# Will this change to a Trainium2 kernel pass its check?

The kernel runs 3 model parts in a row (unet, mamba780, pythia1b) on the 8 cores of one Trainium2 chip. It is written with Tile and Bass and kept as a source tree under src/, which a build step joins into one file. The check builds it, runs it in the instruction-level simulator with the race detector on, and compares the outputs with a reference. The source before the change passes.

## The change

~~~diff
--- a/src/common/tables.py
+++ b/src/common/tables.py
@@ -1,4 +1,4 @@
-SILU, EXP_LN, EXP, GELU = "silu_and_others", "natural_log_exp_and_others", "exp_and_others", "gelu_apprx_tanh_and_others"
+SILU, EXP_LN, EXP, SQRT, GELU = "silu_and_others", "natural_log_exp_and_others", "exp_and_others", "sqrt_and_others", "gelu_apprx_tanh_and_others"
 def load_table(k, name):
     k.act.preload_act_table_set(name)
 
--- a/src/mamba/output.py
+++ b/src/mamba/output.py
@@ -1,4 +1,4 @@
-from src.common.kernel import ALU, AXIS, BF
+from src.common.kernel import ACT, ALU, AXIS, BF
 from src.common.stream import RING, TURN, ring
 from src.mamba.config import EPS, INNER, LAST
 from src.mamba.plan import L_O
@@ -67,13 +67,14 @@
     pe.matmul(bank_s[:, 0:LAST], s["ones_f"][0:LAST, :], s["dgs"][:]).then_inc(k.sem("mo.pe24"), 1)
     v.wait_ge(k.sem("mo.pe24"), 3)
     v.tensor_scalar(s["rsb"][:], bank_s[:, 0:LAST], 1.0 / INNER, EPS, ALU.mult, ALU.add).then_inc(dv, 1)
-    k.pool.wait_ge(dv, 3)
-    k.pool.tensor_tensor(s["rsb"][:], s["rsb"][:], s["neghalf"][:, 0:LAST], ALU.pow).then_inc(k.sem("mo.pool24"), 1)
-    squares_scale(k)
-    v.wait_ge(k.sem("mo.pool24"), 1)
+    k.act.wait_ge(dv, 3)
+    k.act.activation(s["rsb"][:], s["rsb"][:], ACT.Sqrt).then_inc(k.sem("mo.rs"), 1)
+    v.wait_ge(k.sem("mo.rs"), 1)
+    v.reciprocal(s["rsb"][:], s["rsb"][:]).then_inc(dv, 1)
+    v.wait_ge(dv, 4)
     y = bank[:, 0 : 12 * LAST].rearrange("p (c t) -> p c t", t=LAST)
     v.tensor_tensor(s["xf"][:], y, s["rsb"][:].unsqueeze(1).to_broadcast([128, 12, LAST]), ALU.mult).then_inc(dv, 1)
-    v.wait_ge(dv, 4)
+    v.wait_ge(dv, 5)
     v.wait_ge(k.sem("mo.x"), 4)
     v.tensor_tensor(s["xT"][:, 0:12], s["xf"][:], s["xres"][:], ALU.add).then_inc(dv, 1)
 
--- a/src/pythia/norm.py
+++ b/src/pythia/norm.py
@@ -1,4 +1,4 @@
-from src.common.kernel import ALU
+from src.common.kernel import ACT, ALU
 from src.pythia.config import CH, CHUNKS, EPS, OWN, TOK
 def total(k, src, out):
     order = [*range(OWN), *range(CHUNKS - OWN)]
@@ -8,9 +8,9 @@
 def normalize(k, bank):
     s, v, pe, dv = k.sb, k.dve, k.pe, k.sem("pn.dv")
     x, xf, shape = s["xT"][:, 0:OWN], s["xf"], [128, OWN, TOK]
-    pe.wait_ge(k.sem("mo.dv24"), 5)
+    pe.wait_ge(k.sem("mo.dv24"), 6)
     total(k, x, bank[:, 0:TOK])
-    k.act.wait_ge(k.sem("mo.dv24"), 5)
+    k.act.wait_ge(k.sem("mo.dv24"), 6)
     k.act.copy(s["xT"][:, OWN:CHUNKS], s["xT"][:, 0 : CHUNKS - OWN]).then_inc(k.sem("pn.ac"), 1)
     v.wait_ge(k.sem("pn.pe"), 1)
     v.tensor_scalar(s["lnm"][:], bank[:, 0:TOK], 1.0 / CH, None, ALU.mult).then_inc(dv, 1)
@@ -22,15 +22,17 @@
     total(k, s["xsq"], bank[:, TOK : 2 * TOK])
     v.wait_ge(k.sem("pn.pe"), 2)
     v.tensor_scalar(s["lnr"][:], bank[:, TOK : 2 * TOK], 1.0 / CH, EPS, ALU.mult, ALU.add).then_inc(dv, 1)
-    k.pool.wait_ge(dv, 4)
-    k.pool.tensor_tensor(s["lnr"][:], s["lnr"][:], s["neghalf"][:, 0:TOK], ALU.pow).then_inc(k.sem("pn.pool"), 1)
-    v.wait_ge(k.sem("pn.pool"), 1)
+    k.act.wait_ge(dv, 4)
+    k.act.activation(s["lnr"][:], s["lnr"][:], ACT.Sqrt).then_inc(k.sem("pn.ac"), 1)
+    v.wait_ge(k.sem("pn.ac"), 2)
+    v.reciprocal(s["lnr"][:], s["lnr"][:]).then_inc(dv, 1)
+    v.wait_ge(dv, 5)
     v.tensor_tensor(s["xh"][:], xf[:], s["lnr"][:].unsqueeze(1).to_broadcast(shape), ALU.mult).then_inc(dv, 1)
 def affine(k, i, out):
     s, v, done = k.sb, k.dve, k.sem(("pn.h", "pn.m")[i])
     x, t, h = s["xh"], s["pt1"], s[out]
     v.wait_ge(k.sem("pg.dv"), 4)
-    v.wait_ge(k.sem("pn.dv"), 5)
+    v.wait_ge(k.sem("pn.dv"), 6)
     if i:
         v.wait_ge(k.sem("pn.h"), 4)
     for n, (a, b) in enumerate(((0, OWN), (OWN, CHUNKS))):
--- a/src/schedule.py
+++ b/src/schedule.py
@@ -2,7 +2,7 @@
 from src.common.exchange import PIECES, arrival, on_rank0_wait, sends_done
 from src.common.kernel import BF
 from src.common.warm import warm
-from src.common.tables import EXP, GELU, SILU, load_table
+from src.common.tables import EXP, GELU, SILU, SQRT, load_table
 from src.mamba import conv as m_conv, decay, gate, norm, output as m_output, plan as mamba, prep, proj, rows, ssd
 from src.pythia import attention as p_attention, ffn, norm as p_norm, output as p_output, plan as pythia, prep as p_prep, qkv as p_qkv
 from src.unet import attention, conv, load, output, plan as unet
@@ -17,7 +17,6 @@
     prep.masks(k)
     conv.block1(k)
     load.late_dmas(k)
-    load.vectors(k)
     k.act.wait_ge(arrival(k, 0, "B"), 16)
     prep.dmas(k)
     warm(k, 12, k.ps[7])
@@ -123,13 +122,16 @@
     p_prep.gains(k)
     warm(k, 12, k.ps[7])
     k.sp.wait_ge(k.sem("un.own"), 16)
-    k.sp.wait_ge(k.sem("mg.r24"), 64)
 def pythia_layer(k, y1):
     b = k.ps
-    load_table(k, EXP)
+    load_table(k, SQRT)
+    k.sp.wait_ge(k.sem("mo.xp"), 1)
+    k.sp.wait_ge(k.sem("mg.r24"), 64)
     stream.issue(k, pythia.L_PO, pythia.last(k))
     m_output.sum24(k, b[6], b[7])
     p_norm.normalize(k, b[7])
+    load_table(k, EXP)
+    m_output.squares_scale(k)
     rows.partial(k, 0, 2, (b[3], b[4], b[5]))
     rows.partial(k, 1, 1, (b[0], b[1], b[2]))
     k.pe.wait_ge(k.sem("mr.ev"), 3)
@@ -178,12 +180,11 @@
     y1 = k.nc.dram_tensor("y1_rows", [384, 1536], BF)
     with arena.section(k, "unet"):
         unet_layer(k)
-    with arena.section(k, "mamba", [y0]):
+    with arena.section(k, "mamba", [y0, y1]):
         mamba_layer(k, y0)
-    store(k, 0, y0)
-    with arena.section(k, "pythia", [y1]):
         pythia_layer(k, y1)
     store(k, 1, y1)
+    store(k, 0, y0)
     with arena.section(k, "rows"):
         last_rows(k)
     k.nc.sync.dma_start(out=k.outs[2], in_=k.sb["y2row"][:])
--- a/src/unet/conv.py
+++ b/src/unet/conv.py
@@ -5,7 +5,7 @@
 from src.unet.config import B1, B2, BA, CHUNKS, COL, CUT, G1, G2, GA, S1, S2, ZERO
 from src.unet import load
 from src.unet.plan import L_C1, L_C2
-def convolve(k, c, w, first, g, wide, fold):
+def convolve(k, c, w, first, g, wide, fold, between=None):
     pe, cv = k.pe, k.sem("un.cv")
     def taps(chunks, a, b, begin, end):
         for j in range(3):
@@ -22,6 +22,8 @@
     taps((8, 9), 0, 512, False, False)
     pe.wait_ge(arrival(k, c, "B"), 16)
     taps(range(8), 256, 512, False, True).then_inc(cv, 1)
+    if between:
+        between(k)
     for j in range(3):
         for ch in range(CHUNKS):
             for q in range(4):
@@ -54,7 +56,7 @@
     activate(k, 0, wide, fold, ACT.Silu)
     send(k, 0, "gA", CUT)
 def convolve1(k):
-    convolve(k, 0, k.sb["wc1"], L_C1, k.sb["gA"], k.ps[4], k.ps[5])
+    convolve(k, 0, k.sb["wc1"], L_C1, k.sb["gA"], k.ps[4], k.ps[5], load.vectors)
 def block2(k):
     vec, v, cv = k.sb["vec"], k.dve, k.sem("un.cv")
     wide, fold = k.ps[4][:], k.ps[5][:, 0:128]
~~~

## Review

The change merges the mamba and pythia arena sections, moves load.vectors, swaps pow for Sqrt and reciprocal, and moves waits. What do the lines from 80 on in src/schedule.py show about mamba_layer's end and pythia_layer?

~~~text
$ cat -n src/schedule.py | sed -n '80,159p'
80	    decay.fades(k, 4, b[7])
81	    m_conv.taps(k, 1)
82	    proj.gate(k, b[6], 2, "mn.dv", 2)
83	    gate.copy_z(k, 2, b[6])
84	    k.pool.wait_ge(k.sem("mj.pe"), 4)
85	    rows.residual(k)
86	    got = output.send_rows(k, y0)
87	    rows.repeat(k)
88	    for x in (2, 3, 4):
89	        m_conv.taps(k, x)
90	    load_table(k, SILU)
91	    for x in range(5):
92	        m_conv.activate(k, x)
93	    ssd.link(k, b[7])
94	    proj.gate(k, b[6], 1, "mg.z", 1)
95	    gate.copy_z(k, 1, b[6])
96	    ssd.turn(k)
97	    ssd.values(k)
98	    k.pe.wait_ge(k.sem("mf.ac"), 16)
99	    proj.gate(k, b[6], 0, "mg.z", 2)
100	    gate.copy_z(k, 0, b[6])
101	    gate.silu(k, 2)
102	    k.pe.wait_ge(k.sem("mf.ac"), 18)
103	    ssd.states(k, b[7], b[0])
104	    for c in (1, 0):
105	        gate.silu(k, c)
106	    ssd.inside(k, 2, b[4])
107	    ssd.carried(k, 2, b[7])
108	    gate.gate(k, 2, b[4])
109	    ssd.inside(k, 1, b[5])
110	    ssd.carried_pe(k, 1, b[0])
111	    ssd.inside(k, 0, b[3])
112	    gate.turn(k, 2, b[6])
113	    ssd.carried_dve(k, 1, b[0])
114	    m_output.partial24(k, b[7])
115	    k.pe.wait_ge(k.sem("mg.t"), 2)
116	    k.pe.wait_ge(k.sem("ms.dv"), 13)
117	    m_output.residual(k, b[4], b[6], b[0])
118	    for c, bank, out in ((1, b[5], b[1]), (0, b[3], b[2])):
119	        gate.gate(k, c, bank)
120	        gate.turn(k, c, out)
121	    on_rank0_wait(k, "un.rows", got)
122	    rows.squares_send(k)
123	    p_prep.gains(k)
124	    warm(k, 12, k.ps[7])
125	    k.sp.wait_ge(k.sem("un.own"), 16)
126	    k.sp.wait_ge(k.sem("mg.r24"), 64)
127	def pythia_layer(k, y1):
128	    b = k.ps
129	    load_table(k, EXP)
130	    stream.issue(k, pythia.L_PO, pythia.last(k))
131	    m_output.sum24(k, b[6], b[7])
132	    p_norm.normalize(k, b[7])
133	    rows.partial(k, 0, 2, (b[3], b[4], b[5]))
134	    rows.partial(k, 1, 1, (b[0], b[1], b[2]))
135	    k.pe.wait_ge(k.sem("mr.ev"), 3)
136	    rows.partial(k, 2, 0, (b[3], b[4], b[5]))
137	    p_norm.affine(k, 0, "ha")
138	    p_norm.affine(k, 1, "hm")
139	    p_output.begin(k)
140	    p_qkv.project(k, 0, b[7])
141	    k.pe.wait_ge(k.sem("mr.ev"), 6)
142	    p_qkv.project(k, 1, b[0])
143	    p_qkv.project(k, 2, b[1])
144	    p_qkv.finish(k, (b[7], b[0], b[1]), b[2])
145	    p_attention.scores(k, b[2], b[0])
146	    p_attention.softmax(k, b[0])
147	    ffn.up(k, b[6], range(0, 4))
148	    k.pe.wait_ge(k.sem("pq.dv"), 4)
149	    p_attention.turn(k, b[1], b[2])
150	    p_attention.mix(k, b[7])
151	    ffn.up(k, b[6], range(4, 8))
152	    load_table(k, GELU)
153	    ffn.gelu(k, b[6])
154	    k.pe.wait_ge(k.sem("mr.ev"), 9)
155	    rows.finish(k, (b[3], b[4], b[5]))
156	    p_output.partial(k, b[0])
157	    got = rows.send(k, y1)
158	    p_output.send(k, b[0])
159	    k.sp.wait_ge(k.sem("mo.own"), 16 * 9)
~~~

Lines 80 to 159 show that stream.issue for pythia.L_PO follows the mg.r24 wait, and that normalize precedes rows.partial. How does src/mamba/output.py define sum24 and squares_scale, and where is mo.xp?

~~~text
$ cat -n src/mamba/output.py | sed -n '1,80p'
1	from src.common.kernel import ALU, AXIS, BF
2	from src.common.stream import RING, TURN, ring
3	from src.mamba.config import EPS, INNER, LAST
4	from src.mamba.plan import L_O
5	def residual(k, bank_a, bank_b, bank_c):
6	    s, pe, a = k.sb, k.pe, k.act
7	    wide, fold, eye, x = bank_a[:].bitcast(BF), bank_b[:].bitcast(BF), s["eye_bf"], s["xrow"]
8	    for ch in range(10):
9	        dst = wide[0:LAST, 128 * ch : 128 * ch + 128] if ch < 8 else fold[0:LAST, 128 * (ch - 8) : 128 * (ch - 7)]
10	        mm = pe.transpose(dst, s["yT"][:, ch, 384 - LAST : 384], eye[:])
11	    mm.then_inc(k.sem("mo.xp"), 1)
12	    by = x[:, 0:1280].rearrange("p (r q) -> p r q", q=160)
13	    a.wait_ge(k.sem("mo.xp"), 1)
14	    a.copy(by[:, :, 0:128], wide[0:LAST, 0:1024].rearrange("p (r q) -> p r q", q=128))
15	    for h in range(2):
16	        a.copy(by[:, :, 128 + h : 160 : 2], fold[0:LAST, 128 * h : 128 * h + 128].rearrange("p (r c) -> p r c", r=8)).then_inc(k.sem("mo.x"), 1)
17	    a.wait_ge(k.sem("mo.x"), 2)
18	    a.copy(x[:, 1280:1536], x[:, 0:256]).then_inc(k.sem("mo.x"), 1)
19	    turned = bank_c[:].bitcast(BF)[:, 0 : 12 * LAST]
20	    pe.wait_ge(k.sem("mo.x"), 3)
21	    for ch in range(12):
22	        mm = pe.transpose(turned[:, LAST * ch : LAST * ch + LAST], x[:, 128 * ch : 128 * ch + 128], eye[0:LAST, 0:LAST])
23	    mm.then_inc(k.sem("mo.xp"), 1)
24	    a.wait_ge(k.sem("mo.xp"), 2)
25	    a.copy(s["xres"][:].rearrange("p c t -> p (c t)"), turned).then_inc(k.sem("mo.x"), 1)
26	def scale(k, out, sums, dv, value, pool):
27	    v = k.dve
28	    v.tensor_reduce(out, sums, AXIS.X, ALU.add).then_inc(dv, 1)
29	    v.wait_ge(dv, value - 1)
30	    v.tensor_scalar(out, out, 1.0 / INNER, EPS, ALU.mult, ALU.add).then_inc(dv, 1)
31	    k.pool.wait_ge(dv, value)
32	    k.pool.tensor_tensor(out, out, k.sb["neghalf"][0 : out.shape[0], 0 : out.shape[1]], ALU.pow).then_inc(pool, 1)
33	def partial24(k, bank):
34	    s, pe, a, p = k.sb, k.pe, k.act, k.pool
35	    pe.wait_ge(ring(k, L_O), TURN * (L_O // RING + 1))
36	    pe.wait_ge(k.sem("mg.t"), 1)
37	    for m in range(3):
38	        for n in range(3):
39	            mm = pe.matmul(bank[32 * n : 32 * n + 32, :], s["gT24"][:, m], s["wor"][:, m, 512 * n : 512 * n + 512], start=(m == 0), stop=(m == 2),
40	                           tile_position=(0, 32 * n))
41	    mm.then_inc(k.sem("mo.pe24"), 1)
42	    a.wait_ge(k.sem("mo.pe24"), 1)
43	    a.copy(s["p24"][:], bank[0:96, :]).then_inc(k.sem("mo.p24"), 1)
44	    how = dict(remote_sem=k.sem("mg.r24"), local_sem=k.sem("mg.l"))
45	    p.wait_ge(k.sem("mg.sq"), 1)
46	    p.remote_dma_broadcast_einops(s["ssg24"][:].unsqueeze(2), s["ssq"][128 - LAST : 128, 2:3], repeat="R p i -> S p R i", **how)
47	    p.wait_ge(k.sem("mo.p24"), 1)
48	    for n in range(3):
49	        dst = s["r24"][:, :, 512 * n : 512 * n + 512]
50	        p.remote_dma_broadcast_einops(dst, s["p24"][32 * n : 32 * n + LAST, :], repeat="R (h a) c -> S (R a) h c", sizes={"h": 2}, **how)
51	def squares_scale(k):
52	    k.dve.wait_ge(k.sem("mr.s"), 16)
53	    scale(k, k.sb["rs"][:], k.sb["ssg"][:].rearrange("p r i -> p i r"), k.sem("mr.dv"), 2, k.sem("mr.pool"))
54	def sum24(k, bank, bank_s):
55	    s, pe, v, dv = k.sb, k.pe, k.dve, k.sem("mo.dv24")
56	    pe.wait_ge(k.sem("mg.r24"), 64)
57	    for ch in range(12):
58	        for h in range(2):
59	            mm = pe.matmul(bank[:, LAST * ch : LAST * ch + LAST], s["r24"][:, h, 128 * ch : 128 * ch + 128], s["pick"][0:96, 32 + 24 * h : 56 + 24 * h],
60	                           start=(h == 0), stop=(h == 1))
61	    mm.then_inc(k.sem("mo.pe24"), 1)
62	    v.wait_ge(k.sem("mg.r24"), 64)
63	    v.tensor_reduce(s["rs24"][:], s["ssg24"][:], AXIS.X, ALU.add).then_inc(dv, 1)
64	    v.wait_ge(dv, 1)
65	    v.tensor_scalar(s["dgs"][:], s["eye"][0:LAST, 0:LAST], s["rs24"][:], None, ALU.mult).then_inc(dv, 1)
66	    pe.wait_ge(dv, 2)
67	    pe.matmul(bank_s[:, 0:LAST], s["ones_f"][0:LAST, :], s["dgs"][:]).then_inc(k.sem("mo.pe24"), 1)
68	    v.wait_ge(k.sem("mo.pe24"), 3)
69	    v.tensor_scalar(s["rsb"][:], bank_s[:, 0:LAST], 1.0 / INNER, EPS, ALU.mult, ALU.add).then_inc(dv, 1)
70	    k.pool.wait_ge(dv, 3)
71	    k.pool.tensor_tensor(s["rsb"][:], s["rsb"][:], s["neghalf"][:, 0:LAST], ALU.pow).then_inc(k.sem("mo.pool24"), 1)
72	    squares_scale(k)
73	    v.wait_ge(k.sem("mo.pool24"), 1)
74	    y = bank[:, 0 : 12 * LAST].rearrange("p (c t) -> p c t", t=LAST)
75	    v.tensor_tensor(s["xf"][:], y, s["rsb"][:].unsqueeze(1).to_broadcast([128, 12, LAST]), ALU.mult).then_inc(dv, 1)
76	    v.wait_ge(dv, 4)
77	    v.wait_ge(k.sem("mo.x"), 4)
78	    v.tensor_tensor(s["xT"][:, 0:12], s["xf"][:], s["xres"][:], ALU.add).then_inc(dv, 1)
~~~

What does a section do with memory and semaphores at its start and end in src/common/arena.py?

~~~text
$ cat -n src/common/arena.py | sed -n '1,80p'
1	from contextlib import contextmanager
2	from src.common.kernel import BF, F32, P
3	BASE, END = 16512, 229344
4	SIZES = dict(CONST=8192, UW=33280, UG=23040, UA=19968, MO=9216, PK=49152, MA=27648, MW=29568, YT=7680, SPARE=4960)
5	START, _at = {}, BASE
6	for _name, _size in SIZES.items():
7	    START[_name] = _at
8	    _at += _size
9	assert _at <= END, _at
10	def pack(region, byte, tensors):
11	    rows = []
12	    for name, shape, dtype in tensors:
13	        size = 2 if dtype == BF else 4
14	        for n in shape[1:]:
15	            size *= n
16	        rows.append((name, shape, dtype, region, byte))
17	        byte += (size + 31) // 32 * 32
18	    assert byte <= SIZES[region], (region, name, byte)
19	    return rows
20	def place(k, plan):
21	    for name, shape, dtype, region, byte in plan:
22	        k.sb[name] = k.nc.alloc_sbuf_tensor_at(name, list(shape), dtype, offset=START[region] + byte)
23	def banks(k):
24	    for i in range(8):
25	        k.ps[i] = k.nc.alloc_psum_tensor(f"bank{i}", [P, 512], F32)
26	@contextmanager
27	def section(k, name, dram=()):
28	    k.sb.touched, k.ps.touched, done = frozenset(), frozenset(), {}
29	    with k.tc.tile_critical(name=name, done=done):
30	        yield
31	        fins = {k.sem(f"{name}.{e}"): eng for e, eng in (("pe", k.pe), ("act", k.act), ("dve", k.dve), ("pool", k.pool), ("sp", k.sp))}
32	        tiles = [t[:] for t in (*(k.sb[n] for n in sorted(k.sb.touched)), *(k.ps[i] for i in sorted(k.ps.touched)), *dram)]
33	        for fin, eng in fins.items():
34	            eng.nop().then_inc(fin, 1)
35	            done[(fin, 1)] = tiles
~~~

arena.py lines 27 to 35 end each section with one nop per engine and list the touched tiles. Which byte offsets and regions do the pythia tiles take, and which loads are pythia.last?

~~~text
$ cat -n src/pythia/plan.py | sed -n '1,80p'
1	from src.common.arena import pack
2	from src.common.kernel import BF, F32, P
3	from src.mamba.plan import LOADS as MAMBA_LOADS
4	from src.pythia.config import CHUNKS, HEAD, NROWS, OWN, TOK, UP
5	PLAN = pack("PK", 0, [("kT", (P, 2, TOK, 128), BF), ("pwq", (P, CHUNKS, HEAD), BF), ("pwk", (P, CHUNKS, HEAD), BF), ("pwv", (P, CHUNKS, HEAD), BF),
6	                      ("vp", (P, TOK, HEAD), BF)])
7	PLAN += pack("MA", 0, [("kp", (P, TOK, HEAD), BF)])
8	PLAN += pack("UW", 0, [("wup", (P, CHUNKS, 128 * UP), BF)])
9	PLAN += [("wdown", (P, UP, 2048), BF, "MW", 0), ("pwo", (P, 2, 2048), BF, "MW", 32768)]
10	PLAN += pack("SPARE", 3712, [("prow", (NROWS, 128), BF), ("pcol", (P, NROWS), F32), ("rot", (64, 64), BF)])
11	PLAN += pack("UA", 1280, [("y2row", (TOK, 2048), BF)])
12	PLAN += pack("UA", 6400, [
13	    ("xT", (P, CHUNKS, TOK), BF), ("ha", (P, CHUNKS, TOK), BF), ("hm", (P, CHUNKS, TOK), BF), ("pgain", (P, 4, CHUNKS, TOK), BF), ("pt1", (P, CHUNKS, TOK), BF),
14	    ("xf", (P, OWN, TOK), F32), ("xsq", (P, OWN, TOK), BF), ("xh", (P, OWN, TOK), BF), ("rsb", (P, TOK), F32), ("lnm", (P, TOK), F32), ("lnr", (P, TOK), F32),
15	    ("dgs", (TOK, TOK), F32), ("qk", (P, 2, 2, TOK), BF), ("vT", (P, 2, TOK), F32), ("prod", (P, 2, TOK), F32), ("sS", (P, TOK), F32),
16	    ("pe1", (TOK, 130), BF), ("pT", (P, TOK), BF), ("dg2", (TOK, 2, TOK), F32), ("rp", (P, 2, TOK), F32), ("mixT", (P, 2, TOK), BF),
17	    ("upb", (P, UP, TOK), F32), ("hid", (P, UP, TOK), BF), ("eye8", (P, 128), BF)])
18	PLAN += pack("MA", 0, [("rv", (P, 8, 2 * TOK), F32), ("po", (P, CHUNKS, TOK), F32), ("ysl", (P, 2, TOK), F32),
19	                          ("y2s", (TOK, HEAD), BF), ("smx", (TOK, 4), F32)])
20	L_KP, L_K, L_Q, L_V, L_VP, L_UP0, L_UP1, L_PO, L_DN0, L_DN1 = range(MAMBA_LOADS, MAMBA_LOADS + 10)
21	def _thirds(dst, src, cuts):
22	    return [(dst[:, a:b], src[:, a:b]) for a, b in zip(cuts, cuts[1:])]
23	def _rows(x):
24	    return x.rearrange("(k p) n -> p k n", p=128)
25	def early(k):
26	    past = k.ins["pythia1b_k_past"].rearrange("b o s e -> s (b o) e")
27	    return [_thirds(k.sb["kp"], past, (0, 8, 16, 24))]
28	def resident(k, names):
29	    past = k.ins["pythia1b_v_past"].rearrange("b o s e -> s (b o) e")
30	    return [_thirds(k.sb["vp"], past, (0, 8, 16, 24)) if x == "p" else _thirds(k.sb[f"pw{x}"], _rows(k.ins[f"pythia1b_w_{x}"]), (0, 6, 11, 16)) for x in names]
31	def up(k, half):
32	    cuts = (0, 3, 6, 8) if half == 0 else (8, 11, 14, 16)
33	    return [_thirds(k.sb["wup"], _rows(k.ins["pythia1b_w_up"]), cuts)]
34	def last(k):
35	    o, dn = _rows(k.ins["pythia1b_w_o"]), _rows(k.ins["pythia1b_w_down"])
36	    w = k.sb["pwo"]
37	    out = [[(w[:, 0], o[:, 0]), (w[:, 1, 0:1024], o[:, 1, 0:1024]), (w[:, 1, 1024:2048], o[:, 1, 1024:2048])]]
38	    return out + [_thirds(k.sb["wdown"], dn, cuts) for cuts in ((0, 2, 3, 4), (4, 6, 7, 8))]
~~~

Which regions and offsets do the mamba tiles take?

~~~text
$ cat -n src/mamba/plan.py | sed -n '1,80p'
1	from concourse import bass
2	from src.common.arena import pack
3	from src.common.kernel import BF, F32, P
4	from src.mamba.config import BC, CH, CHUNKS, DT, EXTRA, LAST, MINE, ROWS, U, WIDTH, Z
5	from src.unet.plan import LOADS as UNET_LOADS
6	KC = CHUNKS + EXTRA
7	PLAN = pack("CONST", 4096, [("tri", (P, 128), F32), ("ones_f", (P, 128), F32), ("mask4", (P, 512), BF), ("mask_f", (P, 512), F32)])
8	PLAN += pack("MW", 0, [("win", (P, KC, WIDTH), BF)])
9	PLAN += pack("CONST", 1632, [("tri_bf", (P, 128), BF), ("dah", (P, 18), BF), ("dal", (P, 18), BF), ("gT24", (P, 3, 32), BF)])
10	PLAN += pack("MO", 0, [("wor", (P, 3, CH), BF)])
11	PLAN += pack("UG", 0, [("rx", (ROWS, 3, CH), BF), ("r24", (96, 2, CH), BF), ("link", (P, 384), BF), ("put2", (P, 2, 128), BF), ("pb", (P, 2, CH), BF),
12	                       ("ssg24", (LAST, 8), F32), ("ssg", (P, 8, 3), F32)])
13	PLAN += pack("UG", 9216, [("yb", (P, 3, 512), BF)])
14	PLAN += pack("UG", 15360, [("p24", (96, 512), BF)])
15	PLAN += pack("MA", 7680, [("rb", (P, 3, CH), BF)])
16	PLAN += pack("UA", 6400, [
17	    ("E", (P, 18, 128), BF), ("vald", (P, 3, MINE), BF), ("vald2", (P, 2, MINE), BF), ("S1", (P, MINE), BF), ("S2", (P, MINE), BF),
18	    ("ysum", (P, 2, MINE), F32)])
19	PLAN += pack("UA", 19456, [("wcol", (P, 10), BF), ("pick", (P, 80), BF)])
20	PLAN += pack("UA", 2560, [("xrow", (LAST, CH), BF), ("xres", (P, 12, LAST), BF)])
21	PLAN += pack("MA", 0, [("sq", (P, CHUNKS, 384), BF)])
22	PLAN += pack("MA", 0, [("sz", (P, 3, MINE), BF), ("mg", (P, 3, MINE), BF), ("gT", (P, 3, 384), BF), ("sqj", (P, MINE), BF)])
23	PLAN += pack("MA", 7680, [("Rb", (P, 384), F32), ("uS", (P, 5, 392), BF), ("valT", (P, 3, 384), BF), ("putT", (P, 384), BF), ("getT", (P, 384), BF)])
24	PLAN += pack("MA", 16992, [
25	    ("dg", (P, 20, 128), BF), ("dskip", (P, 3, 128), BF), ("mvrow", (17, 128), BF), ("trow", (4, 640), BF), ("brow3", (1, 18), BF),
26	    ("gcol", (P, 17), F32), ("tapc", (P, 20), F32), ("b18", (P, 18), F32), ("skc", (P, 3), F32), ("rst", (P, 3), F32),
27	    ("dx", (P, 18), F32), ("dl", (P, 18), F32), ("dt", (P, 18), F32), ("da", (P, 18), F32), ("na", (P, 6), F32), ("nrl", (P, 18), F32),
28	    ("tot", (P, 18), F32), ("er", (P, 18), F32), ("de", (P, 18), F32), ("et", (P, 18), F32), ("ssq", (P, 3), F32),
29	    ("rs", (P, 3), F32), ("rs24", (24, 1), F32), ("pickx", (P, 80), F32)])
30	PLAN += pack("UG", 12288, [("pb2", (P, CH), BF)])
31	FIRST = UNET_LOADS
32	L_Z, L_ZX, L_U, L_UX, L_BC, L_BCX, L_DT, L_DTX, L_O = range(FIRST, FIRST + 9)
33	LOADS = FIRST + 9
34	def _rows(dst, src):
35	    by = src.rearrange("(r q) n -> r q n", q=160)
36	    return [(dst[:, 0:8], src.rearrange("(r q) n -> q r n", q=160)[0:128])] + [(dst[:, 8 + h], by[:, 128 + h : 160 : 2]) for h in range(2)]
37	def _extra(dst, src):
38	    last = src[1408:1440].rearrange("(c h) n -> c h n", h=2)
39	    return [(dst[:, 10], src[1280:1408]), (dst[0:96, 11], src[1440:1536]), (dst[0:16, 12:14], last)]
40	def loads(k):
41	    win, w = k.sb["win"], {x: k.ins[f"mamba780_w_{x}"] for x in ("z", "u", "dt")}
42	    mine = w["u"][:, bass.ds(k.rank(k.sp) * MINE, MINE)]
43	    out = []
44	    for at, n, src in ((Z, MINE, w["z"]), (U, MINE, mine), (BC, 256, w["u"][:, 3072:3328]), (DT, 6, w["dt"])):
45	        out += [_rows(win[:, :, at : at + n], src[0:1280]), _extra(win[:, :, at : at + n], src)]
46	    return out
47	def output_loads(k):
48	    by = k.ins["mamba780_w_o"].rearrange("(m p) n -> p m n", p=128)
49	    return [[(k.sb["wor"][:, m], by[:, m]) for m in range(3)]]
50	def vectors(k):
51	    s, ins = k.sb, {x: k.ins[f"mamba780_{x}"] for x in ("g_a", "taps", "dt_bias", "a_log", "skip", "g_o")}
52	    g, r = ins["g_a"], s["mvrow"]
53	    by = g[0:1280].rearrange("(r q) -> r q", q=160)
54	    out = [(r[0:8, :], by[:, 0:128], False)]
55	    out += [(r[8 + h : 9 + h, :].rearrange("o (r c) -> o r c", r=8), by[:, 128 + h : 160 : 2].unsqueeze(0), True) for h in range(2)]
56	    out += [(r[10:11, :], g[1280:1408].unsqueeze(0), False), (r[11:12, 0:96], g[1440:1536].unsqueeze(0), False)]
57	    out += [(r[12 + h : 13 + h, 0:16], g[1408 + h : 1440 : 2].unsqueeze(0), True) for h in range(2)]
58	    out += [(r[14:17, :], ins["g_o"].rearrange("(m p) -> m p", p=128), False)]
59	    mine = ins["taps"][:, bass.ds(k.rank(k.act) * MINE, MINE)]
60	    out += [(s["trow"][:, 0:384], mine, False), (s["trow"][:, 384:640], ins["taps"][:, 3072:3328], False)]
61	    return out + [(s["brow3"][:, 6 * i : 6 * i + 6], ins[x].unsqueeze(0), False) for i, x in enumerate(("dt_bias", "a_log", "skip"))]
~~~

Which engines and banks do rows.partial, squares_send, finish and send in src/mamba/rows.py use?

~~~text
$ cat -n src/mamba/rows.py | sed -n '1,80p'
1	from src.common.exchange import to_rank0
2	from src.common.kernel import ACT
3	from src.mamba.config import CH, ROWS
4	SLICES = tuple((i, n) for i in range(3) for n in range(3))
5	def residual(k):
6	    s, p = k.sb, k.pool
7	    p.wait_ge(k.sem("un.y"), 4)
8	    p.remote_dma_broadcast_einops(s["rx"][:, :, 0:1280], s["xt"][:, 0:3], remote_sem=k.sem("mr.x"), local_sem=k.sem("mg.l"), rearrange="R (S a) i c -> S a i (R c)")
9	def repeat(k):
10	    k.pool.wait_ge(k.sem("mr.x"), 16)
11	    k.pool.tensor_copy(k.sb["rx"][:, :, 1280:CH], k.sb["rx"][:, :, 0:256]).then_inc(k.sem("mr.dup"), 1)
12	def squares_send(k):
13	    s = k.sb
14	    k.pool.wait_ge(k.sem("mg.sq"), 3)
15	    k.pool.remote_dma_broadcast_einops(s["ssg"][:], s["ssq"][:], remote_sem=k.sem("mr.s"), local_sem=k.sem("mg.l"), repeat="R p i -> S p R i")
16	def partial(k, j, i, banks):
17	    s, pe, a, p = k.sb, k.pe, k.act, k.pool
18	    pe.wait_ge(k.sem("mg.t"), 4)
19	    for n in range(3):
20	        for m in range(3):
21	            mm = pe.matmul(banks[n][:], s["gT"][:, m, 128 * i : 128 * i + 128], s["wor"][:, m, 512 * n : 512 * n + 512], start=(m == 0), stop=(m == 2))
22	        mm.then_inc(k.sem("mr.pe"), 1)
23	    ev = k.sem("mr.ev")
24	    dst = s["pb"][:, j] if j < 2 else s["pb2"][:]
25	    a.wait_ge(k.sem("mr.pool"), 1)
26	    for n in range(3):
27	        a.wait_ge(k.sem("mr.pe"), 3 * j + n + 1)
28	        a.activation(dst[:, 512 * n : 512 * n + 512], banks[n][:], ACT.Identity, scale=s["rs"][:, i : i + 1]).then_inc(ev, 1)
29	    p.wait_ge(ev, 3 * j + 3)
30	    p.remote_dma_broadcast_einops(s["rb"][:, i], dst, remote_sem=k.sem("mr.r"), local_sem=k.sem("mr.l"), rearrange="R (S a) c -> S (R a) c")
31	def finish(k, banks):
32	    s, pe, a = k.sb, k.pe, k.act
33	    pe.wait_ge(k.sem("mr.r"), 48)
34	    pe.wait_ge(k.sem("mr.dup"), 1)
35	    for g in range(3):
36	        group = [(32 * q, i, slice(512 * n, 512 * n + 512)) for q, (i, n) in enumerate(SLICES[4 * g : 4 * g + 4])]
37	        for at, i, cols in group:
38	            pe.matmul(banks[g][at : at + 32, :], s["pick"][:, 0:32], s["rb"][:, i, cols], start=True, stop=False, tile_position=(0, at))
39	        for at, i, cols in group:
40	            mm = pe.matmul(banks[g][at : at + 32, :], s["eye_bf"][0:ROWS, 0:32], s["rx"][:, i, cols], start=False, stop=True, tile_position=(0, at))
41	        mm.then_inc(k.sem("mr.pe"), 1)
42	    for g in range(3):
43	        rows = 128 if g < 2 else 32
44	        a.wait_ge(k.sem("mr.pe"), 10 + g)
45	        a.copy(s["yb"][0:rows, g], banks[g][0:rows, :]).then_inc(k.sem("mr.y"), 1)
46	def send(k, dram):
47	    out = dram.rearrange("(i s a) c -> i s a c", i=3, s=8)
48	    def moves(r):
49	        return [(out[i, r, :, 512 * n : 512 * n + 512], k.sb["yb"][32 * (x % 4) : 32 * (x % 4) + ROWS, x // 4]) for x, (i, n) in enumerate(SLICES)]
50	    k.pool.wait_ge(k.sem("mr.y"), 3)
51	    k.sp.wait_ge(k.sem("mr.y"), 3)
52	    for dst, src in moves(0):
53	        k.sp.dma_start(out=dst, in_=src).then_inc(k.sem("mo.own"), 16)
54	    return to_rank0(k, moves, "mo.rows")
~~~

How does src/mamba/gate.py use its banks and tiles?

~~~text
$ cat -n src/mamba/gate.py | sed -n '1,80p'
1	from src.common.kernel import ACT, ALU, BF
2	from src.mamba.config import MINE
3	def copy_z(k, c, bank):
4	    k.act.wait_ge(k.sem("mj.pe"), 9 - c)
5	    k.act.wait_ge(k.sem("mn.pool"), 1)
6	    k.act.activation(k.sb["sz"][:, c], bank[:, 0:MINE], ACT.Identity, scale=k.sb["rst"][:, c : c + 1]).then_inc(k.sem("mg.z"), 1)
7	def silu(k, c):
8	    k.act.wait_ge(k.sem("mg.z"), 3 - c)
9	    k.act.activation(k.sb["sz"][:, c], k.sb["sz"][:, c], ACT.Silu).then_inc(k.sem("mg.ac"), 1)
10	def gate(k, c, bank):
11	    s, v, a = k.sb, k.dve, k.act
12	    v.wait_ge(k.sem("ms.pe"), 10 - 2 * c)
13	    v.wait_ge(k.sem("mg.ac"), 3 - c)
14	    y = bank[:, 0:MINE]
15	    if c:
16	        v.wait_ge(k.sem("ms.dv"), 14 - c)
17	        v.tensor_tensor(s["ysum"][:, c - 1], y, s["ysum"][:, c - 1], ALU.add).then_inc(k.sem("mg.dv"), 1)
18	        v.wait_ge(k.sem("mg.dv"), 3 - c)
19	        y = s["ysum"][:, c - 1]
20	    v.tensor_tensor(s["mg"][:, c], y, s["sz"][:, c], ALU.mult).then_inc(k.sem("mg.out"), 1)
21	    a.wait_ge(k.sem("mg.out"), 3 - c)
22	    if c < 2:
23	        a.wait_ge(k.sem("mg.sq"), 2 - c)
24	    a.activation(s["sqj"][:], s["mg"][:, c], ACT.Square, accum_out=s["ssq"][:, c : c + 1]).then_inc(k.sem("mg.sq"), 1)
25	def turn(k, c, bank):
26	    s, pe, v, n = k.sb, k.pe, k.dve, 3 - c
27	    b = bank[:].bitcast(BF)
28	    pe.wait_ge(k.sem("mg.out"), n)
29	    for m in range(3):
30	        mm = pe.transpose(b[:, 128 * m : 128 * m + 128], s["mg"][:, c, 128 * m : 128 * m + 128], s["eye_bf"][:])
31	    mm.then_inc(k.sem("mg.pe"), 1)
32	    v.wait_ge(k.sem("mg.pe"), n)
33	    src = b[:, 0:384].rearrange("p (m t) -> p m t", m=3)
34	    gain = s["gcol"][:, 14:17].unsqueeze(2)
35	    if c == 2:
36	        v.tensor_tensor(s["gT24"][:, :, 0:24], src[:, :, 104:128], gain.to_broadcast([128, 3, 24]), ALU.mult).then_inc(k.sem("mg.t"), 1)
37	    v.tensor_tensor(s["gT"][:, :, 128 * c : 128 * c + 128], src, gain.to_broadcast([128, 3, 128]), ALU.mult).then_inc(k.sem("mg.t"), 1)
~~~

Byte hazards now include: pwo over the YT and SPARE bytes, and pythia UA tiles over E, vald, S1, S2, ysum. Which unet tiles lie in SPARE, YT and MA?

~~~text
$ cat -n src/unet/plan.py | sed -n '1,60p'
1	from concourse import bass
2	from src.common.kernel import BF, F32, P
3	from src.unet.config import CHUNKS, MINE, PITCH
4	PLAN = [
5	    ("eye", (P, 128), F32, "CONST", 0),
6	    ("groups", (P, 512), BF, "CONST", 512),
7	    ("groups_f", (P, 512), F32, "UA", 14944),
8	    ("eye_bf", (P, 128), BF, "CONST", 2560),
9	    ("ones_bf", (P, 128), BF, "CONST", 2816),
10	    ("wc1", (P, CHUNKS, 3, MINE), BF, "UW", 0),
11	    ("wc2", (P, CHUNKS, 3, MINE), BF, "UW", 9600),
12	    ("wq", (P, CHUNKS, 192), BF, "UW", 19200),
13	    ("wk", (P, CHUNKS, 192), BF, "UW", 23040),
14	    ("wv", (P, CHUNKS, MINE), BF, "UW", 26880),
15	    ("wo", (P, CHUNKS, MINE), BF, "UW", 30080),
16	    ("gA", (P, CHUNKS, PITCH), BF, "UG", 0),
17	    ("gB", (P, CHUNKS, PITCH), BF, "UG", 11520),
18	    ("xt", (P, 4, MINE), BF, "UA", 0),
19	    ("x0", (P, 512), BF, "UA", 1280),
20	    ("x1", (P, 128), BF, "UA", 2304),
21	    ("xn0", (P, 512), F32, "UA", 2560),
22	    ("xn1", (P, 128), F32, "UA", 4608),
23	    ("h0", (P, 512), BF, "UA", 5120),
24	    ("h1", (P, 128), BF, "UA", 6144),
25	    ("vrow", (16, MINE), BF, "UA", 6400),
26	    ("vrow4", (16, 128), BF, "UA", 6720),
27	    ("vec", (P, 11, 2), F32, "UA", 6976),
28	    ("gn_st", (P, 12), F32, "UA", 7072),
29	    ("gn_mv", (P, 4), F32, "UA", 7136),
30	    ("gn_gm", (P, 4), F32, "UA", 7168),
31	    ("gn_hi", (P, 4), BF, "CONST", 1536),
32	    ("gn_lo", (P, 4), BF, "CONST", 1568),
33	    ("gn_ms", (P, 2), F32, "CONST", 1600),
34	    ("gn_sc", (P, 2), F32, "UA", 7200),
35	    ("gn_bi", (P, 2), F32, "UA", 7232),
36	    ("brow", (4, 128), BF, "UA", 7264),
37	    ("brv", (1, MINE), BF, "UA", 7520),
38	    ("bcol", (P, 4), F32, "UA", 7840),
39	    ("bvb", (P, MINE), F32, "UA", 7872),
40	    ("q0", (P, 512), BF, "UA", 8512),
41	    ("k0", (P, 512), BF, "UA", 9536),
42	    ("qs", (P, 256), BF, "UA", 10560),
43	    ("ks", (P, 512), BF, "UA", 11072),
44	    ("v0", (P, 4, MINE), BF, "UA", 12096),
45	    ("negm", (P, 3, 4), BF, "UA", 13376),
46	    ("mrow", (P, 512), BF, "UA", 13408),
47	    ("mrowc", (P, 256), BF, "UA", 14432),
48	    ("rec0", (P, 512), F32, "UA", 14944),
49	    ("rec1", (P, 128), F32, "UA", 16992),
50	    ("inv64", (P, 128), BF, "CONST", 3072),
51	    ("warm", (P, 512), BF, "MA", 26496),
52	    ("neghalf", (P, 128), F32, "CONST", 3456),
53	    ("pt", (P, 2, 4, 512), BF, "UG", 0),
54	    ("ptc", (P, 4, 512), BF, "MA", 12288),
55	    ("yT", (P, CHUNKS, 384), BF, "YT", 0),
56	]
57	L_C1, L_C2, L_Q, L_QS, L_K, L_KS, L_V, L_VS, L_O = 0, 3, 6, 7, 8, 9, 10, 11, 12
58	LOADS = 13
59	def _rows(dst, src):
60	    by = src.rearrange("(r q) n -> r q n", q=160)
~~~

How do src/mamba/ssd.py functions use E, vald, S1, S2 and ysum?

~~~text
$ cat -n src/mamba/ssd.py | sed -n '1,80p'
1	from src.common.kernel import ALU, BF
2	from src.mamba.config import HEAD, HEADS, MINE
3	def heads(ap):
4	    return ap.rearrange("p (h e) -> p h e", h=HEADS)
5	def over(col, c, n):
6	    return col[:, HEADS * c : HEADS * c + HEADS].unsqueeze(2).to_broadcast([128, HEADS, n])
7	def link(k, bank):
8	    s, pe, a, v = k.sb, k.pe, k.act, k.dve
9	    pe.wait_ge(k.sem("mc.ac"), 2)
10	    for c in range(3):
11	        t = slice(128 * c, 128 * c + 128)
12	        mm = pe.matmul(bank[:, t], s["putT"][:, t], s["getT"][:, t])
13	    mm.then_inc(k.sem("ms.pe"), 1)
14	    a.wait_ge(k.sem("ms.pe"), 1)
15	    a.copy(s["link"][:], bank[:, 0:384]).then_inc(k.sem("ms.ac"), 1)
16	    v.wait_ge(k.sem("ms.ac"), 1)
17	    for c in range(3):
18	        v.wait_ge(k.sem("mf.ac"), 6 * c + 6)
19	        e = s["E"][:, 6 * c : 6 * c + 6]
20	        v.tensor_tensor(e, e, s["link"][:, 128 * c : 128 * c + 128].unsqueeze(1).to_broadcast([128, HEADS, 128]), ALU.mult).then_inc(k.sem("ms.dv"), 1)
21	def turn(k):
22	    s, pe, sp = k.sb, k.pe, k.sem("ms.pe")
23	    b4, b5, eye = k.ps[4][:].bitcast(BF), k.ps[5][:].bitcast(BF), s["eye_bf"]
24	    pe.wait_ge(k.sem("mc.ac"), 5)
25	    for c in range(3):
26	        for m in range(3):
27	            dst = (b4[:, 512 * c : 512 * c + 384] if c < 2 else b5[:, 0:384])[:, 128 * m : 128 * m + 128]
28	            mm = pe.transpose(dst, s["valT"][:, m, 128 * c : 128 * c + 128], eye[:])
29	        if c == 1:
30	            mm.then_inc(sp, 1)
31	    for c in range(2):
32	        mm = pe.transpose(b5[:, 512 + 128 * c : 640 + 128 * c], s["putT"][:, 128 * c : 128 * c + 128], eye[:])
33	    mm.then_inc(sp, 1)
34	def values(k):
35	    s, v, a, sp, dv = k.sb, k.dve, k.act, k.sem("ms.pe"), k.sem("ms.dv")
36	    b4, b5 = k.ps[4][:].bitcast(BF), k.ps[5][:].bitcast(BF)
37	    a.wait_ge(sp, 3)
38	    a.copy(s["put2"][:].rearrange("p c n -> p (c n)"), b5[:, 512:768]).then_inc(k.sem("ms.ac"), 1)
39	    v.wait_ge(sp, 2)
40	    for c in range(2):
41	        v.tensor_tensor(heads(s["vald"][:, c]), heads(b4[:, 512 * c : 512 * c + 384]), over(s["dt"], c, HEAD), ALU.mult).then_inc(dv, 1)
42	    v.wait_ge(k.sem("md.ac"), 7)
43	    for c in range(2):
44	        v.wait_ge(dv, 4 + c)
45	        v.tensor_tensor(heads(s["vald2"][:, c]), heads(s["vald"][:, c]), over(s["de"], c, HEAD), ALU.mult).then_inc(dv, 1)
46	    v.wait_ge(k.sem("ms.ac"), 2)
47	    v.tensor_tensor(heads(s["vald"][:, 2]), heads(b5[:, 0:384]), over(s["dt"], 2, HEAD), ALU.mult).then_inc(dv, 1)
48	def states(k, bank1, bank2):
49	    s, pe, v, sp, dv = k.sb, k.pe, k.dve, k.sem("ms.pe"), k.sem("ms.dv")
50	    pe.wait_ge(dv, 7)
51	    pe.wait_ge(k.sem("ms.ac"), 2)
52	    for c, bank in enumerate((bank1, bank2)):
53	        pe.matmul(bank[:, 0:MINE], s["put2"][:, c], s["vald2"][:, c]).then_inc(sp, 1)
54	    v.wait_ge(sp, 4)
55	    v.tensor_copy(s["S1"][:], bank1[:, 0:MINE]).then_inc(dv, 1)
56	    v.tensor_tensor(heads(s["Rb"][:]), heads(bank1[:, 0:MINE]), over(s["et"], 1, HEAD), ALU.mult).then_inc(dv, 1)
57	    v.wait_ge(sp, 5)
58	    v.wait_ge(dv, 10)
59	    v.tensor_tensor(s["S2"][:], s["Rb"][:], bank2[:, 0:MINE], ALU.add).then_inc(dv, 1)
60	def inside(k, c, bank):
61	    s, pe = k.sb, k.pe
62	    pe.wait_ge(k.sem("ms.dv"), 8)
63	    for m in range(3):
64	        pe.matmul(bank[:, 128 * m : 128 * m + 128], s["valT"][:, m, 128 * c : 128 * c + 128], s["dskip"][:, m], start=(m == 0), stop=False, skip_group_check=True)
65	    for h in range(HEADS):
66	        mm = pe.matmul(bank[:, HEAD * h : HEAD * h + HEAD], s["E"][:, 6 * c + h], s["vald"][:, c, HEAD * h : HEAD * h + HEAD],
67	                       start=False, stop=(h == HEADS - 1), skip_group_check=True)
68	    mm.then_inc(k.sem("ms.pe"), 1)
69	def carried_pe(k, c, bank):
70	    k.pe.wait_ge(k.sem("ms.dv"), 11)
71	    k.pe.matmul(bank[:, 0:MINE], k.sb["getT"][:, 128 * c : 128 * c + 128], k.sb["S2" if c == 2 else "S1"][:]).then_inc(k.sem("ms.pe"), 1)
72	def carried_dve(k, c, bank):
73	    k.dve.wait_ge(k.sem("ms.pe"), 11 - 2 * c)
74	    k.dve.tensor_tensor(heads(k.sb["ysum"][:, c - 1]), heads(bank[:, 0:MINE]), over(k.sb["er"], c, HEAD), ALU.mult).then_inc(k.sem("ms.dv"), 1)
75	def carried(k, c, bank):
76	    carried_pe(k, c, bank)
77	    carried_dve(k, c, bank)
~~~

Which lines of src/ name yT or the banks ps[2] and ps[3]?

~~~text
$ grep -rnE '"yT"|ps\[[23]\]|"vrow4?"|"brow"|"brv"' src
src/mamba/proj.py:13:            mm = pe.matmul(bank[:, 6 * i : 6 * i + 6], s["yT"][:, ch, 128 * i : 128 * i + 128], s["win"][:, ch, DT:DT_END], start=(ch == 0), stop=(ch == 9))
src/mamba/proj.py:17:        mm = k.pe.matmul(bank[:, 0:384], k.sb["win"][:, ch, first : first + 128], k.sb["yT"][:, ch], start=(ch == 0), stop=(ch == 9))
src/mamba/proj.py:22:        mm = k.pe.matmul(bank[:, 0:384], k.sb["yT"][:, ch, 128 * i : 128 * i + 128], k.sb["win"][:, ch, Z : Z + MINE], start=(ch == 0), stop=(ch == 9))
src/mamba/norm.py:7:    y, sq = k.sb["yT"], k.sb["sq"]
src/mamba/output.py:10:        mm = pe.transpose(dst, s["yT"][:, ch, 384 - LAST : 384], eye[:])
src/schedule.py:163:    p_output.rows(k, k.ps[2])
src/unet/output.py:10:            mm = pe.matmul(k.ps[2][:, a:b], s["wo"][:, ch, 0:128], g[:, ch, COL + a : COL + b], start=(first and ch == 0), stop=(last and ch == 7), skip_group_check=True)
src/unet/output.py:22:            mm = pe.matmul(k.ps[3][32 * j : 32 * j + 32, 0:128], s["wo"][:, ch, 128:160], g[:, ch, at : at + 128],
src/unet/output.py:26:    v.scalar_tensor_tensor(s["x0"][:], k.ps[2][:], vec[:, BO, 0:1], s["xn0"][:], ALU.add, ALU.add).then_inc(y, 1)
src/unet/output.py:28:    v.scalar_tensor_tensor(s["x1"][:], k.ps[3][:, 0:128], vec[:, BO, 1:2], s["xn1"][:], ALU.add, ALU.add).then_inc(y, 1)
src/unet/output.py:30:    gather160(k, 4, s["yT"], 0, s["x0"][:, 0:384], s["x1"], 256)
src/unet/plan.py:25:    ("vrow", (16, MINE), BF, "UA", 6400),
src/unet/plan.py:26:    ("vrow4", (16, 128), BF, "UA", 6720),
src/unet/plan.py:36:    ("brow", (4, 128), BF, "UA", 7264),
src/unet/plan.py:37:    ("brv", (1, MINE), BF, "UA", 7520),
src/unet/plan.py:55:    ("yT", (P, CHUNKS, 384), BF, "YT", 0),
src/unet/conv.py:69:    convolve(k, 1, k.sb["wc2"], L_C2, k.sb["gB"], k.ps[2], k.ps[3])
src/unet/conv.py:73:    for a, (out, bank, x) in enumerate((("xn0", k.ps[2][:], "x0"), ("xn1", k.ps[3][:, 0:128], "x1"))):
src/unet/load.py:15:        k.act.dma_start(out=s["vrow"][i : i + 1, :], in_=ins[f"unet_{name}"].unsqueeze(0)).then_inc(k.sem("in.v1"), 16)
src/unet/load.py:24:        k.act.dma_start(out=s["vrow"][i : i + 1, :], in_=row).then_inc(lv, 16)
src/unet/load.py:28:        k.act.dma_start(out=s["brow"][2 * i : 2 * i + 1, :], in_=row[:, bass.ds(odd * 192, 128)]).then_inc(lv, 16)
src/unet/load.py:30:            k.act.dma_start(out=s["brow"][2 * i + 1 : 2 * i + 2, half : half + 64], in_=row[:, 128:192]).then_inc(lv, 16)
src/unet/load.py:32:    k.act.dma_start(out=s["brv"][:, 0:128], in_=row[:, bass.ds(odd * 192, 128)]).then_inc(lv, 16)
src/unet/load.py:33:    k.act.dma_start(out=s["brv"][:, 128:160], in_=row[:, bass.ds(odd * 32 + 128, 32)]).then_inc(lv, 16)
src/unet/load.py:35:    src = k.sb["vrow"][0:n, 128:160].unsqueeze(1).to_broadcast([n, 4, 32])
src/unet/load.py:36:    return k.dve.tensor_copy(k.sb["vrow4"][0:n].rearrange("p (j c) -> p j c", j=4), src)
src/unet/load.py:59:    cols, eye = k.ps[2][:].bitcast(BF), s["eye_bf"]
src/unet/load.py:63:    pe.transpose(cols[:, 0:2], s["vrow"][0:2, 0:128], eye[0:2, 0:2])
src/unet/load.py:64:    pe.transpose(cols[:, 16:18], s["vrow4"][0:2], eye[0:2, 0:2]).then_inc(tp, 1)
src/unet/load.py:70:    cols, eye = k.ps[2][:].bitcast(BF), s["eye_bf"]
src/unet/load.py:74:    pe.transpose(cols[:, 0:NV], s["vrow"][0:NV, 0:128], eye[0:NV, 0:NV])
src/unet/load.py:75:    pe.transpose(cols[:, 16 : 16 + NV], s["vrow4"][0:NV], eye[0:NV, 0:NV])
src/unet/load.py:76:    pe.transpose(cols[:, 32:36], s["brow"][:], eye[0:4, 0:4])
src/unet/load.py:77:    pe.matmul(k.ps[3][:, 0:160], s["ones_bf"][0:1, :], s["brv"][:]).then_inc(tp, 1)
src/unet/load.py:82:    v.tensor_copy(s["bvb"][:], k.ps[3][:, 0:160]).then_inc(dv, 1)
src/unet/qkv.py:32:            mm = k.pe.matmul(k.ps[3][64 * half : 64 * half + 64, 0:256], k.sb["wq"][:, ch, 128:192], k.sb["gA"][:, ch, at : at + 256],
src/unet/qkv.py:39:            mm = k.pe.matmul(k.ps[2][half : half + 64, :], k.sb["wk"][:, ch, 128:192], k.sb["gA"][:, ch, COL : COL + 512],
src/unet/qkv.py:57:    a.activation(s["ks"][:], k.ps[2][:], ACT.Identity, bias=s["bcol"][:, 3:4]).then_inc(qa, 1)
src/unet/qkv.py:61:    v.tensor_scalar(s["qs"][:], k.ps[3][:, 0:256], 0.125, s["bcol"][:, 1:2], ALU.mult, ALU.add).then_inc(qd, 1)
~~~

No line shows another tile in SPARE below 3712 in the three plans, and yT is named in mamba proj, norm line 7 and output line 10. Which engine reads yT in src/mamba/norm.py and what orders it before the PE?

~~~text
$ cat -n src/mamba/norm.py | sed -n '1,50p'
1	from src.common.exchange import arrival
2	from src.common.kernel import ACT, ALU
3	from src.mamba.config import CH, CHUNKS, EPS
4	GATHER = 4
5	SPLIT = (("mn.sqd", range(0, 6)), ("mn.sqa", range(6, 10)))
6	def squares(k):
7	    y, sq = k.sb["yT"], k.sb["sq"]
8	    for eng in (k.dve, k.act):
9	        for piece, value in (("A", 48), ("F", 96), ("B", 48)):
10	            eng.wait_ge(arrival(k, GATHER, piece), value)
11	    for ch in SPLIT[0][1]:
12	        k.dve.tensor_tensor(sq[:, ch], y[:, ch], y[:, ch], ALU.mult).then_inc(k.sem("mn.sqd"), 1)
13	    for ch in SPLIT[1][1]:
14	        k.act.activation(sq[:, ch], y[:, ch], ACT.Square).then_inc(k.sem("mn.sqa"), 1)
15	def sums(k, bank):
16	    s, pe, v, tp, dv = k.sb, k.pe, k.dve, k.sem("mn.pe"), k.sem("mn.dv")
17	    for name, chunks in SPLIT:
18	        pe.wait_ge(k.sem(name), len(chunks))
19	    for i in range(3):
20	        for ch in range(CHUNKS):
21	            mm = pe.matmul(bank[:, i : i + 1], s["sq"][:, ch, 128 * i : 128 * i + 128], s["wcol"][:, ch : ch + 1], start=(ch == 0), stop=(ch == 9))
22	    mm.then_inc(tp, 1)
23	    v.wait_ge(tp, 1)
24	    v.tensor_scalar(s["rst"][:], bank[:, 0:3], 1.0 / CH, EPS, ALU.mult, ALU.add).then_inc(dv, 1)
25	    k.pool.wait_ge(dv, 1)
26	    k.pool.tensor_tensor(s["rst"][:], s["rst"][:], s["neghalf"][:, 0:3], ALU.pow).then_inc(k.sem("mn.pool"), 1)
27	def spread(k, bank):
28	    s, pe, tp = k.sb, k.pe, k.sem("mn.pe")
29	    pe.wait_ge(k.sem("mn.pool"), 1)
30	    for i in range(3):
31	        mm = pe.matmul(bank[:, 128 * i : 128 * i + 128], s["rst"][:, i : i + 1].to_broadcast([128, 128]), s["eye"][:])
32	    mm.then_inc(tp, 1)
33	    k.dve.wait_ge(tp, 2)
34	    k.dve.tensor_copy(s["Rb"][:], bank[:, 0:384]).then_inc(k.sem("mn.dv"), 1)
~~~

PE waits mn.sqd and mn.sqa before the later yT reads. How does src/mamba/proj.py guard the win reads and which counters does it use?

~~~text
$ cat -n src/mamba/proj.py | sed -n '1,45p'
1	from src.common.exchange import arrival
2	from src.mamba.config import CHUNKS, DT, DT_END, MINE, Z
3	from src.mamba.norm import GATHER
4	def begin(k):
5	    for piece, value in (("A", 48), ("F", 96), ("B", 48)):
6	        k.pe.wait_ge(arrival(k, GATHER, piece), value)
7	    k.pe.wait_ge(k.sem("mp.w"), 14)
8	    k.pe.wait_ge(k.sem("un.y"), 4)
9	def dt(k, bank):
10	    s, pe = k.sb, k.pe
11	    for i in range(3):
12	        for ch in range(CHUNKS):
13	            mm = pe.matmul(bank[:, 6 * i : 6 * i + 6], s["yT"][:, ch, 128 * i : 128 * i + 128], s["win"][:, ch, DT:DT_END], start=(ch == 0), stop=(ch == 9))
14	    mm.then_inc(k.sem("mj.pe"), 1)
15	def channels(k, bank, first):
16	    for ch in range(CHUNKS):
17	        mm = k.pe.matmul(bank[:, 0:384], k.sb["win"][:, ch, first : first + 128], k.sb["yT"][:, ch], start=(ch == 0), stop=(ch == 9))
18	    mm.then_inc(k.sem("mj.pe"), 1)
19	def gate(k, bank, i, sem, value):
20	    k.pe.wait_ge(k.sem(sem), value)
21	    for ch in range(CHUNKS):
22	        mm = k.pe.matmul(bank[:, 0:384], k.sb["yT"][:, ch, 128 * i : 128 * i + 128], k.sb["win"][:, ch, Z : Z + MINE], start=(ch == 0), stop=(ch == 9))
23	    mm.then_inc(k.sem("mj.pe"), 1)
~~~

Every hazard found is closed except the unread ffn.py and the simulator's Sqrt details. What does the check of the changed kernel report?

## Verdict

1. The change merges the mamba and pythia sections, replaces two Pool pow steps by ACT Sqrt and DVE reciprocal, and moves load.vectors.
2. pwo and wdown cover MW, YT and SPARE below 3712. win and yT readers on DVE and ACT end before PE waits (mp.w 14, mn.sqd, mn.sqa); PE's last yT read is output.py line 10, which increments mo.xp. SP now waits mo.xp 1 before L_PO. Closed.
3. xf, dgs and xT overwrite E, vald and S1. DVE passed mg.pe 3, which follows PE's ssd reads. Closed.
4. Banks: PE waited mo.x 3 before b[6], mg.t 4 before b[3] to b[5]; mo.dv24 6 implies mo.x 4, so b[0] is free. Closed.
5. mo.dv24 reaches 3, 4 by reciprocal, 5, 6; pn.dv reaches 6. Counts agree.
6. squares_scale follows normalize; partial waits mr.pool 1, and mr.s needs only squares_send from mamba. No cycle. Remote rb writes still follow mr.s 16.
7. y0 is stored after the merged section, whose Pool waited un.rows.
8. Open: ffn.py and Sqrt numerics were not read; each is likely harmless. The heaviest risk, item 2, comes out ordered.

Forecast: passes.

## The check

~~~text
tile_stack_unet_mamba780_pythia1b.py: 36 modules, 1784 lines
Relative error of output 0 in the simulator: 2.764e-03
Relative error of output 1 in the simulator: 4.705e-03
Relative error of output 2 in the simulator: 5.471e-03
1 passed
~~~

## What the pass rests on

The check passed with relative errors 2.764e-03, 4.705e-03 and 5.471e-03, so the run reported no race or deadlock. Is the SP wait on mo.xp what orders the L_PO load after the PE reads of yT?

The SP wait on mo.xp 1 guards the YT bytes. The pwo load of L_PO starts at MW 32768, which is YT 3200 because MW holds 29568 bytes, and it overwrites yT, which m_output.residual transposes on PE (output.py line 10). With the section boundary gone, mg.r24 64 orders SP only behind the PE work of partial24, which stands before residual. Without the wait, the DMA write and the PE reads have no order, and the race detector should report them.

~~~diff
--- a/src/schedule.py
+++ b/src/schedule.py
@@ -125,7 +125,6 @@
 def pythia_layer(k, y1):
     b = k.ps
     load_table(k, SQRT)
-    k.sp.wait_ge(k.sem("mo.xp"), 1)
     k.sp.wait_ge(k.sem("mg.r24"), 64)
     stream.issue(k, pythia.L_PO, pythia.last(k))
     m_output.sum24(k, b[6], b[7])
~~~

Data race: the race detector likely names yT, read by the PE transposes of output.py line 10, and pwo or wdown, written by the SP queue's DMA in stream.issue.

~~~text
tile_stack_unet_mamba780_pythia1b.py: 36 modules, 1783 lines
E   concourse.bass_interp.WorkerRaceCondition: Worker process crashed during simulation: 1 (exit code 1), 2 (exit code 1), 3 (exit code 1), 4 (exit code 1), 5 (exit code 1), 6 (exit code 1), 7 (exit code 1), 8 (exit code 1)
E   Worker 1 raised bass_rust.RaceCondition: Single-core race (core 0)
E   WRITE(timed_kernel/pwo_218) without proper synchronization with prior op READ(timed_kernel/yT_144) which is PE instruction #1039, but this WRITE is only synchronized with PE instructions through #1034. The current op is SDMA packets on HWDGE queue of SP (qSPDynamicHW) engines 0,1,2,3,4,5,6,7,8,9,10,11,12,13,14,15 (#90 on engine 0).
E   Prior Instruction I-2374 :  PE Matmult out=[dt.bfloat16@bank4_set+512:[[1024, 24], [1, 128]]] in=[dt.bfloat16@timed_kernel/eye_bf_97_set:[[128, 128], [1, 128]], dt.bfloat16@timed_kernel/yT_144_set+1896:[[3840, 128], [1, 24]]] start_tensor_calc=True stop_tensor_calc=True is_transpose=True tile_size=(128, 32) tile_position=(0, 0)  layer=timed_kernel
E   Current Instruction I-2708 :  SP DMACopy wait:S[w5]>=144 out=[dt.bfloat16@timed_kernel/pwo_218_set:[[4096, 128], [1, 2048]]] in=[dt.bfloat16@pythia1b_w_o_set:[[2048, 128], [1, 2048]]] queue=qSPDynamicHW mode=Copy oob_is_err=True cce_op=AluOpType.bypass single_packet=False ant_dge_precooked=True  update:S[w5]+=16 layer=timed_kernel
E   Prior READ AP: PhysicalAccessPattern(ap=[[3840, 128], [1, 24]], offset=1896, dtype=dt.bfloat16, dynamic_ap_info=None, memref='timed_kernel/yT_144', memsetref='timed_kernel/yT_144_set', shape_register=None, bass_ap=None)
E   Current WRITE AP: PhysicalAccessPattern(ap=[[4096, 128], [1, 2048]], offset=0, dtype=dt.bfloat16, dynamic_ap_info=None, memref='timed_kernel/pwo_218', memsetref='timed_kernel/pwo_218_set', shape_register=None, bass_ap=None)
E   Shadow view of prior READ:1711
E   Shadow view of current WRITE:1878
E   Prior Instruction Traceback:
E     File "test_sim_stack_unet_mamba780_pythia1b.py", line 1161, in test_tile_stack_unet_mamba780_pythia1b
E       _rtest()
E     File "test_sim_stack_unet_mamba780_pythia1b.py", line 867, in test_tile_stack_unet_mamba780_pythia1b
E       _ret = tile_stack_unet_mamba780_pythia1b_kernel(tc, ins, outs)
E     File "src/main.py:9, in tile_stack_unet_mamba780_pythia1b_kernel
E       schedule__run(common_kernel__Kernel(tc, ins, outs))
E     File "src/schedule.py:183, in schedule__run
E       schedule__mamba_layer(k, y0)
E     File "src/schedule.py:116, in schedule__mamba_layer
E       mamba_output__residual(k, b[4], b[6], b[0])
E     File "src/mamba/output.py:10, in mamba_output__residual
E       mm = pe.transpose(dst, s["yT"][:, ch, 384 - mamba_config__LAST : 384], eye[:])
E   Current Instruction Traceback:
E     File "test_sim_stack_unet_mamba780_pythia1b.py", line 1161, in test_tile_stack_unet_mamba780_pythia1b
E       _rtest()
E     File "test_sim_stack_unet_mamba780_pythia1b.py", line 867, in test_tile_stack_unet_mamba780_pythia1b
E       _ret = tile_stack_unet_mamba780_pythia1b_kernel(tc, ins, outs)
E     File "src/main.py:9, in tile_stack_unet_mamba780_pythia1b_kernel
E       schedule__run(common_kernel__Kernel(tc, ins, outs))
E     File "src/schedule.py:184, in schedule__run
E       schedule__pythia_layer(k, y1)
E     File "src/schedule.py:129, in schedule__pythia_layer
E       common_stream__issue(k, pythia_plan__L_PO, pythia_plan__last(k))
E     File "src/common/stream.py:11, in common_stream__issue
E       k.sp.dma_start(out=dst, in_=src).then_inc(common_stream__ring(k, i), 16)
E   caused by RuntimeError: in instruction I-2708: OpDebugInfo(OpDebugInfoData { op_name: None, tensorizer_id: None, filename: Some("tile_stack_unet_mamba780_pythia1b.py"), lineno: Some(175), bass_funcname: Some("common_stream__issue"), kernel_name: Some("test_tile_stack_unet_mamba780_pythia1b:timed_kernel"), 
E   (The other workers' errors are in this exception's `raised`, and on stderr.)
1 failed
~~~

## Why

The changed kernel passes with mamba_layer and pythia_layer in one section. In src/schedule.py, SP waits for mo.xp 1 before stream.issue loads pwo, whose bytes overlap yT in YT. PE increments mo.xp after the yT transposes in src/mamba/output.py, line 10. Without that wait, and with the mg.r24 64 wait kept, the run raised RaceCondition: the pwo write on the SP queue was synchronized with PE only through #1034, while the yT read was #1039. The runs do not isolate the Sqrt and reciprocal steps, the new mo.dv24 and pn.dv counts, or the moved load.vectors. To carry away: the pwo load over yT's bytes held with a section boundary after PE's last yT read, or with the mo.xp wait in its place, and raced when neither stood between them.

Read before the verdict: src/schedule.py:80-159, src/mamba/output.py:1-80, src/common/arena.py:1-80, src/pythia/plan.py:1-80, src/mamba/plan.py:1-80, src/mamba/rows.py:1-80, src/mamba/gate.py:1-80, src/unet/plan.py:1-60, src/mamba/ssd.py:1-80, src/mamba/norm.py:1-50, src/mamba/proj.py:1-45.
